# Will this change to a Trainium2 kernel pass its check?

The kernel runs 3 model parts in a row (nomic, lumina, bloom560) on the 8 cores of one Trainium2 chip. It is written with Tile and Bass and kept as a source tree under src/, which a build step joins into one file. The check builds it, runs it in the instruction-level simulator with the race detector on, and compares the outputs with a reference. The source before the change passes.

## The change

~~~diff
--- a/src/common/attention.py
+++ b/src/common/attention.py
@@ -7,31 +7,31 @@
 from src.common.sems import Count, Ring, Slot
 MAXROW = slice(64, 65)
 LAG = 2
-WIDE = (0, 2, 4)
-PRODUCTS = (6, 7)
 def constants(KT, QT, V):
     return [(KT[64:128, :, :], -1.0), (QT[64:128, :, :], 0.0), (V[:, :, :, 64:128], 1.0)]
 class Attention:
-    def __init__(self, core, name, small, region, sums_region, queries, unit, keys):
-        self.core, self.name, self.unit, self.keys = core, name, unit, keys
+    def __init__(self, core, name, small, regions, sums_region, queries, unit, keys, firsts, products):
+        self.core, self.name, self.unit, self.keys, self.firsts, self.banks = core, name, unit, keys, firsts, products
         self.tiles, self.query_tiles = keys // 128, queries // 128
         self.parts = ceil(keys / (2 * BANK))
         self.width = keys // (2 * self.parts)
         self.part = small.take(f"{name}_part", [128, 3, self.query_tiles, self.parts], F32)
         self.top = small.take(f"{name}_top", [128, 3, self.query_tiles], BF16)
-        self.probs = Ring(Slot(region.take(f"{name}_p{i}", [128, 2, unit], BF16)) for i in range(4))
+        self.probs = Ring(Slot(region.take(f"{name}_p{i}", [128, 2, unit], BF16)) for i, region in enumerate(regions))
         self.sums = Slot(sums_region.take(f"{name}_sums", [64, unit], F32))
         self.scaled, self.exps, self.products = [], {}, {}
     def bind(self, KT, QT, V, dest):
         self.KT, self.QT, self.V, self.dest = KT, QT, V, dest
-    def guard(self, fork):
+    def guard(self, fork, ready):
         with fork.body():
+            for m in ready:
+                m.wait(self.core.nc.tensor)
             self._maxima()
     def _maxima(self):
         core, pe, v, act = self.core, self.core.nc.tensor, self.core.nc.vector, self.core.nc.scalar
         pes, dves, acts = (Count(core.tc, f"{self.name}_max_{eng}") for eng in ("pe", "dve", "act"))
-        wide, rows = core.banks.wide(*WIDE), Ring(Slot(core.banks.slot[b].view) for b in PRODUCTS)
-        for slot, b in zip(rows.slots, PRODUCTS):
+        wide, rows = core.banks.wide(*self.firsts), Ring(Slot(core.banks.slot[b].view) for b in self.banks)
+        for slot, b in zip(rows.slots, self.banks):
             slot.give(*core.banks.slot[b].owed)
         for h in range(3):
             for q in range(self.query_tiles):
@@ -56,12 +56,14 @@
                 out, in_ = self.QT[MAXROW, h, 128 * first:128 * last], bank[0:1, 0:128 * (last - first)]
                 slot.give(acts.by(act.activation(out, in_, mybir.ActivationFunctionType.Copy)))
         acts.mark().wait(pe)
-    def run(self, units, beside=()):
-        self.units, n = units, self.tiles // 2
+    def run(self, units, valued, beside=(), on_dve=(), late=((), ())):
+        self.units, self.valued, self.on_dve, n = units, valued, on_dve, self.tiles // 2
         steps = [(u, s) for u in range(len(units)) for s in range(n)]
-        self.wide = self.core.banks.wide(*WIDE)
+        self.wide = self.core.banks.wide(*self.firsts)
         for i in range(len(steps) + LAG + 2):
             if i < len(steps):
+                for m in late[1] if steps[i] == (late[0], 0) else ():
+                    m.wait(self.core.nc.tensor)
                 self._scores(*steps[i])
             if LAG <= i < len(steps) + LAG:
                 self._product(*steps[i - LAG])
@@ -87,9 +89,10 @@
     def _product(self, u, s):
         core, h = self.core, self.units[u][0]
         p, mark = self.exps.pop((u, s))
-        bank = core.banks.slot[PRODUCTS[u % 2]]
+        bank = core.banks.slot[self.banks[u % 2]]
         ps = (bank.view if s else bank.take(core.nc.tensor))[:, 0:self.unit]
-        mark.wait(core.nc.tensor)
+        for m in (*(() if u or s else self.valued), mark):
+            m.wait(core.nc.tensor)
         for b in range(2):
             kt = 2 * s + b
             inst = core.nc.tensor.matmul(ps, lhsT=self.V[:, kt, h, :], rhs=p.view[:, b, :], start=kt == 0, stop=kt == self.tiles - 1)
@@ -97,10 +100,14 @@
         p.give(self.products[u])
     def _normalize(self, u):
         core, v, (h, j) = self.core, self.core.nc.vector, self.units[u]
-        bank, done, w = core.banks.slot[PRODUCTS[u % 2]], self.products.pop(u), self.unit
-        sums = self.sums.take(core.nc.scalar)[:, :]
-        ln = core.on_act(sums, bank.view[64:128, 0:w], "Ln", (done,))
-        core.on_act(sums, sums, "Exp", (ln,), scale=-1.0).wait(v)
+        bank, done, w = core.banks.slot[self.banks[u % 2]], self.products.pop(u), self.unit
+        sums = self.sums.take(v if u in self.on_dve else core.nc.scalar)[:, :]
+        if u in self.on_dve:
+            done.wait(v)
+            core.dve.by(v.reciprocal(sums, bank.view[64:128, 0:w])).wait(v)
+        else:
+            ln = core.on_act(sums, bank.view[64:128, 0:w], "Ln", (done,))
+            core.on_act(sums, sums, "Exp", (ln,), scale=-1.0).wait(v)
         mark = core.dve.by(v.tensor_mul(self.dest(h, slice(w * j, w * (j + 1))), bank.view[0:64, 0:w], sums))
         bank.give(mark)
         self.sums.give(mark)
--- a/src/lumina/attention.py
+++ b/src/lumina/attention.py
@@ -7,13 +7,13 @@
     return after[0]
 def bound(core):
     t = core.t
-    att = Attention(core, "l_att", t["small"], t["l_att_at"], t["l_att_at"], T, UNIT, T)
+    att = Attention(core, "l_att", t["small"], t["l_probs_at"], t["l_sums_at"], T, UNIT, T, (6, 4, 0), (2, 3))
     def dest(h, cols):
         return t["l_mixA"][64 * h:64 * (h + 1), cols] if h < 2 else t["l_mixB"][:, cols]
     att.bind(t["l_KT"], t["l_QT"], t["l_V"], dest)
     return att
-UNITS = [(h, j) for j in (1, 0) for h in range(2)] + [(2, 1), (2, 0)]
-ORDER = (range(4, 8), range(8, 12), range(2, 4), range(2))
+UNITS = [(h, j) for j in range(2) for h in range(2)] + [(2, 1), (2, 0)]
+ORDER = (range(8, 12), range(4, 8), range(2, 4), range(2))
 def send(core, exchange, scaled):
     t = core.t
     def single(slots):
@@ -24,6 +24,6 @@
     def pair(slots):
         return lambda r: [(r ^ s, t["l_mixT"][:, s if s > 3 else 8 + s, :], t["l_mixA"][:, BLOCK * s:BLOCK * (s + 1)]) for s in slots]
     far, near = range(4, 8), range(4)
-    moves = pair(far), pair(near), single(far), single(near)
+    moves = pair(near), pair(far), single(far), single(near)
     return [exchange.post(f"l_mix{i}", m, [scaled[last]]) for i, (m, last) in enumerate(zip(moves, (1, 3, 4, 5)))]
 
--- a/src/lumina/flow.py
+++ b/src/lumina/flow.py
@@ -13,16 +13,18 @@
 from src.lumina.config import EARLY, FT, KD, UNIT
 def layer(core, exchange, own, near, far, y_came):
     pe, v = core.nc.tensor, core.nc.vector
-    rope = Rope(core, core.t["l_rope_at"], UNIT, "pairs", core.banks.ring(0, 4, 5), core.banks.ring(2), core.banks.ring(1))
-    vring, tiles = core.banks.ring(3, 6, 7), iter(range(8))
+    rope = Rope(core, core.t["l_rope_at"], UNIT, "pairs", core.banks.ring(0, 4, 5), core.banks.ring(2, 3), core.banks.ring(1))
+    vring, tiles, valued = core.banks.ring(6, 7), iter(range(8)), []
     att = l_att.bound(core)
     fork = Fork(core, core.t["l_bound"]["flag"][:, :], [core.l_bounded])
     jobs = [[l_qkv.job(core, kind, chunk) for kind in ("single", "keys", "queries")] for chunk in range(2)]
+    def value():
+        valued.append(l_qkv.value(core, vring, next(tiles)))
     def begin(chunk, first, *marks):
         for ms in (first, marks):
             for m in ms:
                 m.wait(pe)
-            l_qkv.value(core, vring, next(tiles))
+            value()
         rope.flush()
         for job in jobs[chunk]:
             rope.open(job)
@@ -30,26 +32,26 @@
     near[1].wait(pe)
     for job in jobs[0][:2]:
         rope.run(job)
-        l_qkv.value(core, vring, next(tiles))
+        value()
     rope.run(jobs[0][2])
     begin(1, [far[0]])
     far[1].wait(pe)
     for i, job in enumerate(jobs[1]):
         rope.run(job)
         if i < 2:
-            l_qkv.value(core, vring, next(tiles))
+            value()
+    keyed = core.dve.mark()
+    while len(valued) < 8:
+        value()
     turned = rope.flush()
-    for b in tiles:
-        l_qkv.value(core, vring, b)
-    turned.wait(pe)
     for m in far:
         m.wait(v)
-    core.l_padded.wait(pe)
-    core.act.mark().wait(pe)
+    for m in (core.l_padded, keyed):
+        m.wait(pe)
     b_cache.values(core, core.now())
-    att.guard(fork)
+    att.guard(fork, [turned])
     gates = [partial(l_out.gate, core, k) for ks in l_att.ORDER for k in ks]
-    scaled = att.run(l_att.UNITS, [[], *(gates[3 * i:3 * i + 3] for i in range(4))])
+    scaled = att.run(l_att.UNITS, valued, [[], *(gates[3 * i:3 * i + 3] for i in range(4))], late=(2, [turned]))
     arrived, attended = l_att.send(core, exchange, scaled), core.now()
     x2 = l_out.project(core, arrived)
     projected = core.pe.mark()
--- a/src/lumina/inputs.py
+++ b/src/lumina/inputs.py
@@ -21,7 +21,7 @@
 def out_projection(core, after):
     def load(rows, k, first):
         core.stream.load(f"l_wo{k}", core.t["l_wo"][rows, k, :], core.ins["lumina_w_o"][bass.ds(first, rows.stop - rows.start), :], after)
-    for k, s in enumerate((4, 5, 6, 7, 0, 1, 2, 3)):
+    for k, s in (*zip(range(4, 8), range(4)), *zip(range(4), range(4, 8))):
         load(slice(0, 128), 4 + k, xored(core.pid >> 1, s // 2) * 384 + ((core.pid + s % 2) & 1) * 192)
     for g in (2, 3, 0, 1):
         for i in range(2):
--- a/src/lumina/out_proj.py
+++ b/src/lumina/out_proj.py
@@ -3,6 +3,7 @@
 from src.common.norms import scaled, scales
 from src.lumina.attention import ORDER
 from src.lumina.config import BLOCK, D, EPS, KD, NEXT, QUARTER
+OUT, TURNED = (0, 1, 4, 5), (6, 7, 2, 3)
 def gate(core, k):
     wo, v = core.t["l_wo"], core.nc.vector
     core.stream.need(v, f"l_wo{k}")
@@ -10,7 +11,7 @@
 def project(core, arrived):
     t, pe, v = core.t, core.nc.tensor, core.nc.vector
     quarters = [slice(QUARTER * q, QUARTER * (q + 1)) for q in range(4)]
-    banks = [core.banks.slot[q].take(pe)[:, 0:QUARTER] for q in range(4)]
+    banks = [core.banks.slot[b].take(pe)[:, 0:QUARTER] for b in OUT]
     for q, ps in enumerate(banks):
         at = QUARTER * q % (D // 2)
         accumulate(core, ps, [(core.c["ident"], t["n_y_main"][:, at:at + QUARTER])], stop=False)
@@ -31,7 +32,8 @@
     for m in arrived:
         m.left.wait(core.nc.scalar)
     for q, ps in enumerate(banks):
-        core.banks.slot[q].give(*core.banks.slot[q].owed, core.on_act(core.t["l_x2"][:, QUARTER * q:QUARTER * (q + 1)], ps, "Copy"))
+        bank = core.banks.slot[OUT[q]]
+        bank.give(*bank.owed, core.on_act(core.t["l_x2"][:, QUARTER * q:QUARTER * (q + 1)], ps, "Copy"))
 def normalize(core, banks):
     t, pe, v = core.t, core.nc.tensor, core.nc.vector
     mo, flat = t["l_mo"][1], t["l_modT"][:, :, :].rearrange("p r m -> p (r m)")
@@ -40,8 +42,8 @@
     turned, n = [], KD // 4
     for q, x2 in enumerate(banks):
         mark = scaled(core, mo, 128, t["l_xn2"][:, QUARTER * q:QUARTER * (q + 1)], x2, moved, q % 2)
-        core.banks.slot[q].give(mark)
-        bank = core.banks.slot[4 + q]
+        core.banks.slot[OUT[q]].give(mark)
+        bank = core.banks.slot[TURNED[q]]
         ps = half_words(bank.take(pe))[:, 0:n * BLOCK].rearrange("p (k c) -> p k c", c=BLOCK)
         mark.wait(pe)
         turned.append((bank, ps, core.pe.by(transposes(core, [(ps[:, i, :], t["l_xn2"][:, 128 * (n * q + i):128 * (n * q + i + 1)]) for i in range(n)]))))
--- a/src/lumina/plan.py
+++ b/src/lumina/plan.py
@@ -27,7 +27,8 @@
     Region(core, P_WORK, S, (N_FIN, N_FIN)).take("l_xn", [128, D // 2], BF16)
     Region(core, P_MOD, P_WORK, (N_FIN, L_QKV)).take("l_xnT", [128, 8, KX, BLOCK], BF16)
     core.t["l_rope_at"] = Region(core, P_WORK, P_TABLES, (L_QKV, L_QKV))
-    core.t["l_att_at"] = Region(core, P_WORK, P_WORK + 12800, (L_ATT, L_ATT))
+    at = W + 9 * 6144, F1 + 6144, P_WORK, P_WORK + 3072, P_WORK + 9216
+    *core.t["l_probs_at"], core.t["l_sums_at"] = [Region(core, a, a + 2048, (L_ATT, L_ATT)) for a in at]
     o = Region(core, P_WORK, P_WORK + 10400, (L_OUT, L_OUT))
     o.take("l_xn2", [128, D], BF16)
     o.at += 3072
--- a/src/lumina/qkv.py
+++ b/src/lumina/qkv.py
@@ -25,5 +25,7 @@
     ps = bank.take(pe)[:, 0:64 * HEADS]
     accumulate(core, ps, [(t["l_xnT"][:, b, k, :], t["l_wf"][:, k, 384:576]) for k in range(KX)], stop=False)
     done = core.pe.by(accumulate(core, ps, [(t["l_ones"][:, :], t["l_vbias"][:, :])], start=False))
-    bank.give(copy_out(core, b % 2 or b > 3, t["l_V"][:, b, :, 0:64], ps.rearrange("p (h e) -> p h e", e=64), done))
+    mark = copy_out(core, b % 2 or b > 3, t["l_V"][:, b, :, 0:64], ps.rearrange("p (h e) -> p h e", e=64), done)
+    bank.give(mark)
+    return mark
 
--- a/src/nomic/attention.py
+++ b/src/nomic/attention.py
@@ -10,7 +10,7 @@
     return mark
 def bound(core):
     t = core.t
-    att = Attention(core, "n_att", t["n_att_at"], t["n_att_at"], t["n_sums_at"], OWN, UNIT, T)
+    att = Attention(core, "n_att", t["n_att_at"], [t["n_att_at"]] * 4, t["n_sums_at"], OWN, UNIT, T, (0, 2, 4), (6, 7))
     def dest(h, cols):
         return t["n_mixA"][64 * h:64 * (h + 1), cols] if h < 2 else t["n_mixB"][:, cols]
     att.bind(t["n_KT"], t["n_QT"], t["n_V"], dest)
--- a/src/nomic/bound.py
+++ b/src/nomic/bound.py
@@ -16,11 +16,11 @@
         mark = self.core.on_act(sq.view[:, :], ps, "Square")
         self.waiting.append((job.kinds, sq, mark))
         return mark
-    def sums(self):
+    def sums(self, but=0):
         core, pe = self.core, self.core.nc.tensor
         if self.at == {"q": 0, "k": KEYS}:
             self.bank.take(pe)
-        while self.waiting:
+        while len(self.waiting) > but:
             kinds, sq, mark = self.waiting.pop(0)
             mark.wait(pe)
             for first in PLACES:
--- a/src/nomic/flow.py
+++ b/src/nomic/flow.py
@@ -44,7 +44,6 @@
     came = prep.share_x(core, exchange, [core.dve.mark(), core.act.mark()])
     n_qkv.gather_single(core)
     ready = [prep.tables(core, side) for side in range(2)]
-    n_bound.stretch(core)
     bulk(core, came)
     lengths = n_bound.Lengths(core, core.t["n_squares_at"], core.banks.slot[4])
     rope = Rope(core, core.t["n_rope_at"], UNIT, "halves", core.banks.ring(0, 1), core.banks.ring(2), lengths=lengths)
@@ -65,13 +64,17 @@
     for i, job in enumerate(jobs[2:]):
         if i == 1:
             came.wait(pe)
-        lengths.sums()
+        if i == 0:
+            lengths.sums(1)
         rope.run(job, 1)
         if i == 0:
             prep.turn_tables(core, core.banks.ring(6, 7), 1, ready[1])
             core.act.mark().wait(v)
+        if i == 1:
+            n_bound.stretch(core)
         if i % 2 == 0:
             n_qkv.value(core, vring, next(tiles))
+        lengths.sums(1)
     n_qkv.value(core, vring, next(tiles))
     lengths.sums()
     longest = lengths.longest()
@@ -79,18 +82,17 @@
     n_qkv.value(core, vring, next(tiles))
     decided = n_bound.decide(core, core.banks.slot[6], [longest])
     for kt in tiles:
-        n_qkv.value(core, vring, kt)
+        valued = n_qkv.value(core, vring, kt)
     turned.wait(pe)
     came.left.wait(v)
     core.padded.wait(pe)
     fork = Fork(core, core.t["n_bound"]["flag"][:, :], [decided])
     free = [*core.now(), came.left]
     n_in.up(core, free)
+    small(core)
     l_in.modulation(core)
-    small(core)
-    core.act.mark().wait(pe)
-    att.guard(fork)
-    arrived = n_att.send(core, exchange, att.run(n_att.UNITS))
+    att.guard(fork, [])
+    arrived = n_att.send(core, exchange, att.run(n_att.UNITS, [valued], on_dve=range(5)))
     core.stream.quiet(arrived[-1])
     n_in.down(core, free)
     l_in.tables(core)
@@ -112,10 +114,10 @@
             core.l_bounded = l_bound.stretch(core)
             core.l_bounded.wait(v)
             core.l_spread = l_prep.spread(core)
-        if m == 9:
-            core.l_bounded = l_bound.decide(core, core.banks.slot[2], core.l_bounded)
         if m == 10:
             l_prep.turn(core, core.banks.ring(0, 1), core.l_spread)
+        if m == 11:
+            core.l_bounded = l_bound.decide(core, core.banks.slot[2], core.l_bounded)
     hid = n_ffn.hidden(core, marks, came, between)
     b_cache.load_keys(core, [core.pe.mark()])
     main_came = n_ffn.sibling(core, exchange, hid)
--- a/src/nomic/qkv.py
+++ b/src/nomic/qkv.py
@@ -30,5 +30,7 @@
     ps = bank.take(pe)[:, 0:64 * HEADS]
     side, at = kt // 5, 128 * (kt % 5)
     done = core.pe.by(accumulate(core, ps, [(t["n_xT"][:, side, k, at:at + 128], t["n_wqkv"][:, 2, k, :]) for k in range(KD)]))
-    bank.give(core.on_act(t["n_V"][:, kt, :, 0:64], ps.rearrange("p (h e) -> p h e", e=64), "Copy", (done,)))
+    mark = core.on_act(t["n_V"][:, kt, :, 0:64], ps.rearrange("p (h e) -> p h e", e=64), "Copy", (done,))
+    bank.give(mark)
+    return mark
 
~~~

## Review

The diff replaces the region l_att_at in src/lumina/plan.py by five small regions at W + 9 * 6144, F1 + 6144, P_WORK, P_WORK + 3072 and P_WORK + 9216. Which other tiles are placed at those addresses, and in which phases do they live?

~~~text
$ cat -n src/lumina/plan.py | sed -n '1,70p'
1	from src.common.arena import Region
2	from src.common.core import BF16, F32
3	from src.common.layout import END, F1, F2, FFN_STATE, KEYS, P, P_FOLDED, P_MOD, P_TABLES, P_WORK, S, W, WO
4	from src.common.norms import Moments
5	from src.common.stages import L_ATT, L_FFN, L_FIN, L_OUT, L_QKV, N_ATT, N_FFN, N_FIN, N_OUT, N_PREP, N_QKV
6	from src.lumina import bound
7	from src.lumina.config import BLOCK, D, EARLY, FT, HEADS, KD, KX, MODS, NEXT, PAIR, T
8	def place(core, low):
9	    w = Region(core, W, W + 9 * 6144, (L_QKV, L_FFN))
10	    for i in range(9):
11	        w.take(f"l_kept{i}" if i < 2 else f"l_unit{i - 2}", [128, 3072], BF16)
12	    w = Region(core, FFN_STATE + 18432, F2, (L_FFN, L_FFN))
13	    for i in range(7, 10):
14	        w.take(f"l_unit{i}", [128, 3072], BF16)
15	    Region(core, WO, F2, (L_QKV, L_OUT)).take("l_wo", [128, KD, D], BF16)
16	    Region(core, P, P_FOLDED, (N_PREP, N_FFN)).take("l_wraw", [128, 3, KD, 64 * HEADS], BF16)
17	    Region(core, P_FOLDED, P_MOD, (N_FFN, L_QKV)).take("l_wf", [128, KX, 3 * 64 * HEADS], BF16)
18	    Region(core, P_MOD, P_TABLES, (N_PREP, N_OUT)).take("l_wmod", [128, KD, MODS * 128], BF16)
19	    low.take("l_cs", [128, 2, T // 128, 32], BF16)
20	    e = Region(core, P_TABLES, S, (N_PREP, N_ATT))
21	    e.take("l_nat", [128, T // 128, 256], BF16, (N_PREP, N_FFN))
22	    Region(core, P_TABLES, S, (N_FIN, L_ATT)).take("l_m2", [128, D], BF16)
23	    e.life = (N_QKV, L_QKV)
24	    e.take("l_tabT", [128, 2, T], BF16)
25	    low.take("l_m5", [128, D], BF16)
26	    Region(core, P_WORK, S, (N_FFN, N_FFN)).take("l_fold", [128, 2, 3, 64 * HEADS], F32)
27	    Region(core, P_WORK, S, (N_FIN, N_FIN)).take("l_xn", [128, D // 2], BF16)
28	    Region(core, P_MOD, P_WORK, (N_FIN, L_QKV)).take("l_xnT", [128, 8, KX, BLOCK], BF16)
29	    core.t["l_rope_at"] = Region(core, P_WORK, P_TABLES, (L_QKV, L_QKV))
30	    core.t["l_att_at"] = Region(core, P_WORK, P_WORK + 12800, (L_ATT, L_ATT))
31	    o = Region(core, P_WORK, P_WORK + 10400, (L_OUT, L_OUT))
32	    o.take("l_xn2", [128, D], BF16)
33	    o.at += 3072
34	    Region(core, o.at, S, (L_FIN, L_FIN)).take("l_gated_y", [128, 512], F32)
35	    o.take("l_h2T_own", [128, KD, BLOCK], BF16, (L_OUT, L_FFN))
36	    e = Region(core, P + 16384, P_WORK, (L_OUT, L_FIN))
37	    e.take("l_h2b", [128, KD, NEXT], BF16)
38	    e.take("l_x2b", [128, 8, NEXT], F32)
39	    e.take("l_bparts", [128, 1024], BF16)
40	    e.take("b_oparts", [128, 1024], BF16)
41	    e.take("l_x2b_own", [128, 8, NEXT], F32)
42	    e.take("l_h2b_own", [128, KD, NEXT], BF16)
43	    e.life = (L_FFN, L_FIN)
44	    e.take("l_hidb", [128, EARLY, NEXT], BF16)
45	    e.take("l_silu", [128, 2, PAIR + NEXT], BF16)
46	    core.t["spare"] = e
47	    s = Region(core, S, END, (N_PREP, L_FIN))
48	    s.take("l_scond", [128, KD], BF16)
49	    s.take("l_modc", [128, MODS], F32)
50	    s.take("l_modT", [128, 8, MODS], F32)
51	    s.take("l_plus", [128, 2, KD], F32)
52	    s.take("l_modb", [128, 8 * MODS], BF16)
53	    s.take("l_bias", [128, 2, 3], F32)
54	    s.take("l_vbias", [1, 64 * HEADS], BF16)
55	    s.take("l_ones", [1, 128], BF16)
56	    core.t["l_mo"] = [Moments(s, f"l_mo{i}", 4) for i in range(2)]
57	    core.t["small"] = s
58	    bound.place(core, s)
59	    a = Region(core, F2, P, (L_QKV, L_ATT))
60	    a.take("l_KT", [128, HEADS, T], BF16)
61	    a.take("l_QT", [128, HEADS, T], BF16)
62	    a.take("l_V", [128, T // 128, HEADS, 128], BF16)
63	    a.life = (L_ATT, L_OUT)
64	    a.take("l_mixA", [128, T], BF16)
65	    a.take("l_mixB", [64, T], BF16)
66	    Region(core, F1 + 3072, WO, (L_QKV, L_OUT)).take("l_mixT", [128, KD, BLOCK], BF16)
67	    b = Region(core, F2, P, (L_OUT, L_FIN))
68	    b.take("l_x2", [128, D], F32)
69	    b.life = (L_OUT, L_FFN)
70	    b.take("l_h2T", [128, KD, BLOCK], BF16)
~~~

plan.py line 29 gives l_rope_at the start P_WORK in L_QKV, line 66 puts l_mixT at F1 + 3072, and line 9 ends the kept units at W + 9 * 6144. Whether l_mixT shares bytes with the new probs is not decided there. What addresses does src/common/layout.py, imported in line 3, give to W, F1, WO, P_WORK and P_TABLES?

~~~text
$ cat -n src/common/layout.py | sed -n '1,60p'
1	LOW, W, A, F1, WO, F2, P, S, END = 16512, 26624, 70400, 101248, 109568, 146432, 169728, 226304, 229368
2	P_FOLDED = P + 13824
3	P_MOD = P_FOLDED + 6912
4	P_WORK = P_MOD + 12288
5	P_TABLES = P_MOD + 27648
6	FFN_STATE = WO
7	KEYS = F1 - 16384
~~~

layout.py gives W 26624, F1 101248, WO 109568 and KEYS F1 - 16384 = 84864, so the first probs tile fills 81920 to 83968, below KEYS, and the second 107392 to 109440, below WO. The last three tiles start at P_WORK, P_WORK + 3072 and P_WORK + 9216, inside the rope region, which starts at P_WORK. Which tiles does the Rope of the diff place there, and when are they freed and flushed?

~~~text
$ cat -n src/common/rope.py | sed -n '1,80p'
1	from src.common.core import BF16, F32
2	from src.common.mm import accumulate
3	from src.common.sems import Ring, Slot
4	class Job:
5	    def __init__(self, parts, cos, sin, dests, norm=None, kinds=""):
6	        self.parts, self.cos, self.sin, self.dests, self.norm, self.kinds = parts, cos, sin, dests, norm, kinds
7	class Norm:
8	    def __init__(self, bias, gain, gained, eps):
9	        self.bias, self.gain, self.gained, self.eps = bias, gain, gained, eps
10	class Rope:
11	    def __init__(self, core, region, width, swap, banks_in, banks_swap, banks_norm=None, lengths=None):
12	        self.core, self.width, self.swap, self.lengths = core, width, core.c[swap], lengths
13	        self.raw = Ring(Slot(region.take(f"rope_raw{i}", [128, width], BF16)) for i in range(3))
14	        self.part = Ring(Slot(region.take(f"rope_part{i}", [128, 2, width], BF16)) for i in range(2))
15	        self.banks_in, self.banks_swap, self.banks_norm = banks_in, banks_swap, banks_norm
16	        if banks_norm:
17	            self.square = Ring(Slot(region.take(f"rope_sq{i}", [128, width], BF16)) for i in range(2))
18	            self.inv = Ring(Slot((region.take(f"rope_ln{i}", [128, width], F32), region.take(f"rope_inv{i}", [128, width], BF16))) for i in range(2))
19	        self.pending, self.opened = [], {}
20	    def run(self, job, lag=1):
21	        self.project(job)
22	        while len(self.pending) > lag:
23	            self._turn(*self.pending.pop(0))
24	    def flush(self):
25	        while self.pending:
26	            self._turn(*self.pending.pop(0))
27	        return self.core.dve.mark()
28	    def open(self, job):
29	        bank = self.banks_in.next()
30	        ps = bank.take(self.core.nc.tensor)[:, 0:self.width]
31	        self.opened[id(job)] = bank, ps
32	        take, pairs = job.parts[0]
33	        accumulate(self.core, take(ps), pairs)
34	    def project(self, job):
35	        core, n = self.core, self.width
36	        if id(job) not in self.opened:
37	            self.open(job)
38	        bank, ps = self.opened.pop(id(job))
39	        for take, pairs in job.parts[1:]:
40	            accumulate(core, take(ps), pairs)
41	        done = core.pe.by(core.last_matmul)
42	        raw = self.raw.next()
43	        raw.take(core.nc.scalar)
44	        if job.norm:
45	            copied = core.on_act(raw.view[:, :], ps, "Identity", (done,), scale=job.norm.gain, bias=job.norm.gained)
46	            sq = self.square.next()
47	            sq.take(core.nc.scalar)
48	            squared = core.on_act(sq.view[:, :], ps, "Square", bias=job.norm.bias)
49	            bank.give(squared)
50	        else:
51	            sq = squared = None
52	            copied = core.on_act(raw.view[:, :], ps, "Copy", (done,))
53	            bank.give(self.lengths.square(job, ps))
54	        self.pending.append((job, raw, copied, sq, squared))
55	    def _scale(self, job, sq, squared):
56	        core, n = self.core, self.width
57	        bank = self.banks_norm.next()
58	        ps = bank.take(core.nc.tensor)[:, 0:n]
59	        squared.wait(core.nc.tensor)
60	        summed = core.pe.by(accumulate(core, ps, [(core.c["heads"], sq.view[:, :])]))
61	        sq.give(summed)
62	        slot = self.inv.next()
63	        ln, inv = slot.take(core.nc.scalar)
64	        mark = core.on_act(ln[:, :], ps, "Ln", (summed,), scale=1.0 / 64, bias=core.c[f"eps{job.norm.eps}"])
65	        bank.give(mark)
66	        return slot, inv, core.on_act(inv[:, :], ln[:, :], "Exp", (mark,), scale=-0.5)
67	    def _turn(self, job, raw, copied, sq, squared):
68	        core, n, v = self.core, self.width, self.core.nc.vector
69	        bank = self.banks_swap.next()
70	        ps = bank.take(core.nc.tensor)[:, 0:n]
71	        copied.wait(core.nc.tensor)
72	        swapped = core.pe.by(accumulate(core, ps, [(self.swap, raw.view[:, :])]))
73	        if job.norm:
74	            slot, inv, inverted = self._scale(job, sq, squared)
75	        part = self.part.next()
76	        part.take(v)
77	        copied.wait(v)
78	        core.dve.by(v.tensor_mul(part.view[:, 0, :], raw.view[:, :], job.cos))
79	        swapped.wait(v)
80	        both = core.dve.by(v.tensor_mul(part.view[:, 1, :], ps, job.sin))
~~~

rope.py lines 13-18 place three raws, two parts, two squares and two ln and inv pairs in that order; flush turns what is pending and returns a vector mark. The last query job may overlap the first attention units, as the diff's late argument suggests. In src/common/attention.py, which waits precede the first scores, exps and products?

~~~text
$ cat -n src/common/attention.py | sed -n '28,107p'
28	        with fork.body():
29	            self._maxima()
30	    def _maxima(self):
31	        core, pe, v, act = self.core, self.core.nc.tensor, self.core.nc.vector, self.core.nc.scalar
32	        pes, dves, acts = (Count(core.tc, f"{self.name}_max_{eng}") for eng in ("pe", "dve", "act"))
33	        wide, rows = core.banks.wide(*WIDE), Ring(Slot(core.banks.slot[b].view) for b in PRODUCTS)
34	        for slot, b in zip(rows.slots, PRODUCTS):
35	            slot.give(*core.banks.slot[b].owed)
36	        for h in range(3):
37	            for q in range(self.query_tiles):
38	                for p in range(self.parts):
39	                    slot = wide.next()
40	                    pair = slot.take(pe)
41	                    for b in range(2):
42	                        at = (2 * p + b) * self.width
43	                        inst = accumulate(core, pair[:, b, 0:self.width], [(self.QT[:, h, 128 * q:128 * (q + 1)], self.KT[:, h, at:at + self.width])])
44	                    pes.by(inst).wait(v)
45	                    slot.give(dves.by(v.tensor_reduce(self.part[:, h, q, p:p + 1], pair[:, :, 0:self.width], mybir.AxisListType.XY, mybir.AluOpType.max)))
46	            dves.mark().wait(v)
47	            dves.by(v.tensor_reduce(self.top[:, h, :], self.part[:, h, :, :], mybir.AxisListType.X, mybir.AluOpType.max)).wait(pe)
48	            for first in range(0, self.query_tiles, BANK // 128):
49	                last = min(first + BANK // 128, self.query_tiles)
50	                slot = rows.next()
51	                bank = slot.take(pe)
52	                for q in range(first, last):
53	                    at = 128 * (q - first)
54	                    inst = pe.matmul(bank[0:1, at:at + 128], lhsT=self.top[:, h, q:q + 1], rhs=core.c["ident"], start=True, stop=True)
55	                pes.by(inst).wait(act)
56	                out, in_ = self.QT[MAXROW, h, 128 * first:128 * last], bank[0:1, 0:128 * (last - first)]
57	                slot.give(acts.by(act.activation(out, in_, mybir.ActivationFunctionType.Copy)))
58	        acts.mark().wait(pe)
59	    def run(self, units, beside=()):
60	        self.units, n = units, self.tiles // 2
61	        steps = [(u, s) for u in range(len(units)) for s in range(n)]
62	        self.wide = self.core.banks.wide(*WIDE)
63	        for i in range(len(steps) + LAG + 2):
64	            if i < len(steps):
65	                self._scores(*steps[i])
66	            if LAG <= i < len(steps) + LAG:
67	                self._product(*steps[i - LAG])
68	            u, s = divmod(i - LAG - 1, n)
69	            if s == n - 1 and u >= 0:
70	                self._normalize(u)
71	                for f in beside[u] if u < len(beside) else ():
72	                    f()
73	        self.core.banks.unwide(self.wide)
74	        return self.scaled
75	    def _scores(self, u, s):
76	        core, (h, j) = self.core, self.units[u]
77	        slot = self.wide.next()
78	        pair = slot.take(core.nc.tensor)
79	        for b in range(2):
80	            kt = 2 * s + b
81	            inst = accumulate(core, pair[:, b, 0:self.unit], [(self.KT[:, h, 128 * kt:128 * (kt + 1)], self.QT[:, h, self.unit * j:self.unit * (j + 1)])])
82	        p, done = self.probs.next(), core.pe.by(inst)
83	        p.take(core.nc.scalar)
84	        mark = core.on_act(p.view[:, :, :], pair[:, :, 0:self.unit], "Exp", (done,), scale=SCALE)
85	        slot.give(mark)
86	        self.exps[u, s] = p, mark
87	    def _product(self, u, s):
88	        core, h = self.core, self.units[u][0]
89	        p, mark = self.exps.pop((u, s))
90	        bank = core.banks.slot[PRODUCTS[u % 2]]
91	        ps = (bank.view if s else bank.take(core.nc.tensor))[:, 0:self.unit]
92	        mark.wait(core.nc.tensor)
93	        for b in range(2):
94	            kt = 2 * s + b
95	            inst = core.nc.tensor.matmul(ps, lhsT=self.V[:, kt, h, :], rhs=p.view[:, b, :], start=kt == 0, stop=kt == self.tiles - 1)
96	        self.products[u] = core.pe.by(inst)
97	        p.give(self.products[u])
98	    def _normalize(self, u):
99	        core, v, (h, j) = self.core, self.core.nc.vector, self.units[u]
100	        bank, done, w = core.banks.slot[PRODUCTS[u % 2]], self.products.pop(u), self.unit
101	        sums = self.sums.take(core.nc.scalar)[:, :]
102	        ln = core.on_act(sums, bank.view[64:128, 0:w], "Ln", (done,))
103	        core.on_act(sums, sums, "Exp", (ln,), scale=-1.0).wait(v)
104	        mark = core.dve.by(v.tensor_mul(self.dest(h, slice(w * j, w * (j + 1))), bank.view[0:64, 0:w], sums))
105	        bank.give(mark)
106	        self.sums.give(mark)
107	        self.scaled.append(mark)
~~~

attention.py lines 75-86 order scores, then exp with its slot take, and line 92 lets the product wait for the exp; the added marks reach those lines only through wait, take and give. Where are Ring, Slot, Count, wait, take, wide, Fork and next defined?

~~~text
$ grep -rnE 'class |def (wait|take|give|wide|unwide|ring|next|body|mark|by|on_act|now|copy_out|need)\b|Region\(' src/common
src/common/params.py:4:class Params:
src/common/arena.py:5:class Arena:
src/common/arena.py:18:class Region:
src/common/arena.py:21:    def take(self, name, shape, dtype, life=None):
src/common/core.py:7:class Core:
src/common/core.py:28:    def now(self):
src/common/core.py:43:    def on_act(self, out, in_, func="Copy", after=(), **kw):
src/common/banks.py:5:class Banks:
src/common/banks.py:9:    def ring(self, *numbers):
src/common/banks.py:11:    def wide(self, *firsts):
src/common/banks.py:17:    def unwide(self, ring):
src/common/stream.py:2:class Stream:
src/common/stream.py:23:    def need(self, eng, *names):
src/common/consts.py:43:    staged = _load(core, Region(core, STAGING, STAGING + 2560, (N_PREP, N_PREP)), "const", narrow, core.stream)
src/common/rope.py:4:class Job:
src/common/rope.py:7:class Norm:
src/common/rope.py:10:class Rope:
src/common/fork.py:3:class Fork:
src/common/fork.py:13:    def body(self):
src/common/attention.py:14:class Attention:
src/common/exchange.py:14:class Post:
src/common/exchange.py:56:class Chore:
src/common/exchange.py:65:class Exchange:
src/common/sems.py:1:class Mark:
src/common/sems.py:4:    def wait(self, eng):
src/common/sems.py:6:class Count:
src/common/sems.py:11:    def by(self, inst, step=1):
src/common/sems.py:15:    def mark(self):
src/common/sems.py:17:    def wait(self, eng, n):
src/common/sems.py:22:class Slot:
src/common/sems.py:25:    def take(self, *engs):
src/common/sems.py:30:    def give(self, *marks):
src/common/sems.py:32:class Ring:
src/common/sems.py:35:    def next(self):
src/common/glu.py:63:def copy_out(core, on_act, out, ps, done):
src/common/norms.py:2:class Moments:
~~~

The grep places the classes Mark, Count, Slot and Ring in src/common/sems.py, at lines 1, 6, 22 and 32. The diff waits for turned first inside the fork body, in guard, and again in run; whether a wait is remembered was not shown. Does Count.wait at line 17 skip a wait that was already issued for the same engine, and what does Slot.take wait for?

~~~text
$ cat -n src/common/sems.py | sed -n '1,45p'
1	class Mark:
2	    def __init__(self, count, n):
3	        self.count, self.n = count, n
4	    def wait(self, eng):
5	        self.count.wait(eng, self.n)
6	class Count:
7	    every = []
8	    def __init__(self, tc, name):
9	        self.name, self.sem, self.n, self.passed = name, tc.alloc_semaphore(name), 0, {}
10	        Count.every.append(self)
11	    def by(self, inst, step=1):
12	        inst.then_inc(self.sem, step)
13	        self.n += step
14	        return Mark(self, self.n)
15	    def mark(self):
16	        return Mark(self, self.n)
17	    def wait(self, eng, n):
18	        key = str(eng.engine)
19	        if n > self.passed.get(key, 0):
20	            eng.wait_ge(self.sem, n)
21	            self.passed[key] = n
22	class Slot:
23	    def __init__(self, view):
24	        self.view, self.owed = view, []
25	    def take(self, *engs):
26	        for mark in self.owed:
27	            for eng in engs:
28	                mark.wait(eng)
29	        return self.view
30	    def give(self, *marks):
31	        self.owed = list(marks)
32	class Ring:
33	    def __init__(self, slots):
34	        self.slots, self.turn = list(slots), 0
35	    def next(self):
36	        slot = self.slots[self.turn % len(self.slots)]
37	        self.turn += 1
38	        return slot
~~~

Yes: sems.py lines 19-21 skip a wait whose number is already in passed for that engine, and Slot.take waits for each owed mark. A wait for turned recorded inside the conditional body could thus suppress the later one in run. Does Fork.body in src/common/fork.py, named by the grep at line 13, restore passed when the body ends?

~~~text
$ cat -n src/common/fork.py | sed -n '1,50p'
1	from contextlib import contextmanager
2	from src.common.sems import Count
3	class Fork:
4	    def __init__(self, core, flag, ready):
5	        self.nc = core.nc
6	        engines = [core.nc.tensor, core.nc.scalar, core.nc.vector]
7	        for eng in engines:
8	            for m in ready:
9	                m.wait(eng)
10	        self.value = core.nc.values_load(flag, engines=[eng.engine for eng in engines], min_val=0, max_val=1,
11	                                         skip_runtime_bounds_check_because="a comparison made it 0 or 1")
12	    @contextmanager
13	    def body(self):
14	        before = [(c, dict(c.passed)) for c in Count.every]
15	        with self.nc.If(self.value > 0):
16	            yield
17	        for c, passed in before:
18	            c.passed = passed
~~~

Yes: fork.py lines 14-18 save passed and put it back, so the wait in run survives. Open: the neighbours of 81920 to 83968 and 107392 to 109440, the DVE's first write of n_sums_at, and banks and squares in the nomic part. Which regions lie in A, W, KEYS and F1, and with which lives?

~~~text
$ grep -rnE 'Region\(core, (W|A|F1|KEYS|LOW)\b|Region\(core, [^P]*(F1|WO|KEYS)\b|\.life = |assert |raise |n_sums_at|n_squares_at|Ring\(Slot\(.*(wide|for b|for f|sq|region)|self\.view\[|def (wide|unwide)|l_kept|b_values' src
src/bloom/plan.py:7:    Region(core, KEYS, F1, (L_QKV, B_ATT)).take("b_KT", [128, B, PAST], BF16)
src/bloom/plan.py:9:    Region(core, WO, WO + 18432, (N_FIN, N_FIN)).take("b_K", [128, B, 2, 256], BF16)
src/bloom/plan.py:16:    Region(core, F1, WO, (L_FFN, END)).take("b_wd", [128, FT, D], BF16)
src/bloom/plan.py:21:    s.life = (L_FFN, END)
src/bloom/plan.py:23:    r.life = (N_PREP, END)
src/schedule.py:34:    region = Region(core, LOW, W, (N_PREP, END))
src/common/params.py:37:        assert k + n <= count
src/common/params.py:41:        assert k + n <= count
src/common/arena.py:7:        assert nc.sbuf_base <= LOW, nc.sbuf_base
src/common/arena.py:11:        assert BASE <= lo and hi <= TOP, (name, lo, hi)
src/common/arena.py:14:            assert hi <= lo2 or hi2 <= lo or last < first2 or last2 < first, f"{name} and {other} share bytes and stages"
src/common/arena.py:20:        self.core, self.at, self.hi, self.life = core, lo, hi, life
src/common/arena.py:24:        assert self.at <= self.hi, f"{name} ends at {self.at}, the region at {self.hi}"
src/common/banks.py:11:    def wide(self, *firsts):
src/common/banks.py:17:    def unwide(self, ring):
src/common/rope.py:13:        self.raw = Ring(Slot(region.take(f"rope_raw{i}", [128, width], BF16)) for i in range(3))
src/common/rope.py:14:        self.part = Ring(Slot(region.take(f"rope_part{i}", [128, 2, width], BF16)) for i in range(2))
src/common/rope.py:17:            self.square = Ring(Slot(region.take(f"rope_sq{i}", [128, width], BF16)) for i in range(2))
src/common/rope.py:18:            self.inv = Ring(Slot((region.take(f"rope_ln{i}", [128, width], F32), region.take(f"rope_inv{i}", [128, width], BF16))) for i in range(2))
src/common/attention.py:22:        self.probs = Ring(Slot(region.take(f"{name}_p{i}", [128, 2, unit], BF16)) for i in range(4))
src/common/attention.py:33:        wide, rows = core.banks.wide(*WIDE), Ring(Slot(core.banks.slot[b].view) for b in PRODUCTS)
src/common/exchange.py:21:            assert self._even(), (self.came, self.own)
src/common/topology.py:14:            assert masks[i], (rank, targets)
src/nomic/flow.py:49:    lengths = n_bound.Lengths(core, core.t["n_squares_at"], core.banks.slot[4])
src/nomic/bound.py:11:        self.ring = Ring(Slot(r.take(f"n_square{i}", [128, UNIT], BF16)) for i, r in enumerate(regions))
src/nomic/plan.py:8:    w = Region(core, W, A, (N_PREP, N_FFN))
src/nomic/plan.py:15:    u = Region(core, WO, F2, (N_ATT, N_FFN))
src/nomic/plan.py:18:    a = Region(core, A, F1, (N_PREP, N_FIN))
src/nomic/plan.py:29:    e = Region(core, F1, F2 + 1024, (N_PREP, N_QKV))
src/nomic/plan.py:33:    core.t["n_squares_at"] = [Region(core, e.at + at, e.at + at + 640, (N_QKV, N_QKV)) for at in (4608, 6144)]
src/nomic/plan.py:42:    core.t["n_sums_at"] = Region(core, k.at, P, (N_QKV, N_ATT))
src/nomic/plan.py:43:    f = Region(core, F1, WO, (N_FIN, L_OUT))
src/nomic/plan.py:46:    f.life = (N_OUT, N_OUT)
src/nomic/plan.py:56:    h.life = (N_FIN, N_FIN)
src/nomic/attention.py:13:    att = Attention(core, "n_att", t["n_att_at"], t["n_att_at"], t["n_sums_at"], OWN, UNIT, T)
src/build.py:87:            assert isinstance(n.ctx, ast.Load) and n.lineno == n.end_lineno, f"{at}: not supported"
src/lumina/plan.py:9:    w = Region(core, W, W + 9 * 6144, (L_QKV, L_FFN))
src/lumina/plan.py:11:        w.take(f"l_kept{i}" if i < 2 else f"l_unit{i - 2}", [128, 3072], BF16)
src/lumina/plan.py:15:    Region(core, WO, F2, (L_QKV, L_OUT)).take("l_wo", [128, KD, D], BF16)
src/lumina/plan.py:23:    e.life = (N_QKV, L_QKV)
(47 lines in all)
~~~

The first 40 of 47 lines put a region A to F1 with life N_PREP to N_FIN and a region F1 to WO with life N_FIN to L_OUT in src/nomic/plan.py, and arena.py line 14 asserts on shared bytes and stages; wide was located at banks.py line 11 but its body is unread. Which tiles of these regions cover 81920 and 107392, and what lay at n_sums_at earlier?

~~~text
$ cat -n src/nomic/plan.py | sed -n '1,66p'
1	from src.common.arena import Region
2	from src.common.core import BF16, F32
3	from src.common.layout import A, F1, F2, P, P_FOLDED, P_MOD, W, WO
4	from src.common.norms import Moments
5	from src.common.stages import L_OUT, N_ATT, N_FFN, N_FIN, N_OUT, N_PREP, N_QKV
6	from src.nomic.config import BLOCK, D, FT, HEADS, KD, OWN, REST, T, UNIT
7	def place(core):
8	    w = Region(core, W, A, (N_PREP, N_FFN))
9	    w.take("n_wqkv", [128, 3, KD, 64 * HEADS], BF16, (N_PREP, N_QKV))
10	    w.take("n_wo", [128, KD, D], BF16, (N_PREP, N_OUT))
11	    w.take("n_wg", [128, KD, FT * 128], BF16)
12	    Region(core, P_FOLDED, P_MOD, (N_PREP, N_QKV)).take("n_wB", [128, KD, 128], BF16)
13	    s = Region(core, w.at, A, (N_QKV, N_ATT))
14	    core.t["n_att_at"] = s
15	    u = Region(core, WO, F2, (N_ATT, N_FFN))
16	    u.take("n_wu", [128, KD, FT * 128], BF16)
17	    u.take("n_wd", [128, FT, D], BF16)
18	    a = Region(core, A, F1, (N_PREP, N_FIN))
19	    a.take("n_rows", [128, 4, D], BF16)
20	    a.take("n_x_main", [128, D], BF16, (N_PREP, N_OUT))
21	    a.take("n_x_rest", [REST, D], BF16, (N_PREP, N_OUT))
22	    core.t["n_mo"] = [Moments(a, f"n_mo{i}", 2) for i in range(2)]
23	    a.take("n_mixT", [128, KD, BLOCK], BF16, (N_ATT, N_OUT))
24	    a.take("n_mixA", [128, OWN], BF16, (N_ATT, N_OUT))
25	    a.take("n_mixB", [64, OWN], BF16, (N_ATT, N_OUT))
26	    a.take("n_x1_main", [128, D], BF16, (N_OUT, N_FIN))
27	    a.take("n_x1T", [128, 2, KD, BLOCK], BF16, (N_OUT, N_FFN))
28	    a.take("n_rs_main", [128, D], BF16, (N_FFN, N_FIN))
29	    e = Region(core, F1, F2 + 1024, (N_PREP, N_QKV))
30	    e.take("n_xT", [128, 2, KD, OWN], BF16)
31	    e.take("n_tabT", [128, 2, T], BF16)
32	    core.t["n_rope_at"] = Region(core, e.at, e.at + 4608, (N_QKV, N_QKV))
33	    core.t["n_squares_at"] = [Region(core, e.at + at, e.at + at + 640, (N_QKV, N_QKV)) for at in (4608, 6144)]
34	    e.take("n_x_nat", [128, 10, D + 256], BF16, (N_PREP, N_PREP))
35	    e.at += 1024 + 2560
36	    e.take("n_cs", [128, 2, 10, 32], BF16, (N_PREP, N_PREP))
37	    k = Region(core, F2 + 1024, P, (N_PREP, N_ATT))
38	    k.take("n_KT", [128, HEADS, T], BF16)
39	    k.take("n_QT", [128, HEADS, OWN], BF16)
40	    k.take("n_V", [128, T // 128, HEADS, 128], BF16)
41	    k.take("n_stretch", [128, 2, 320], BF16, (N_PREP, N_QKV))
42	    core.t["n_sums_at"] = Region(core, k.at, P, (N_QKV, N_ATT))
43	    f = Region(core, F1, WO, (N_FIN, L_OUT))
44	    f.take("n_y_main", [128, D], BF16)
45	    f.take("n_y_rest", [REST, D], BF16)
46	    f.life = (N_OUT, N_OUT)
47	    f.take("n_xhat_main", [128, D], BF16)
48	    f.take("n_xhat_rest", [REST, D], BF16)
49	    h = Region(core, F2, P, (N_FFN, N_FFN))
50	    h.take("n_silu", [128, 2, UNIT], BF16)
51	    h.take("n_hidT", [128, FT, UNIT], BF16, (N_FFN, N_FIN))
52	    h.take("n_part_main", [128, D], BF16, (N_FFN, N_FIN))
53	    h.take("n_part_rest", [2 * REST, D], BF16, (N_FFN, N_FIN))
54	    h.take("n_rs_rest", [REST, D], BF16, (N_FFN, N_FIN))
55	    h.take("n_x1_rest", [REST, D], BF16, (N_OUT, N_FIN))
56	    h.life = (N_FIN, N_FIN)
57	    h.take("n_mid_main", [128, D], F32)
58	    h.take("n_mid_rest", [REST, D], F32)
~~~

plan.py lines 18-28 end region A in N_FIN, and n_sums_at starts behind n_stretch; banks.py stays unread. Only two squares exist at line 33, and n_stretch lives to N_QKV. In src/nomic/bound.py, do sums(1) and the moved stretch respect the squares and their sources?

~~~text
$ cat -n src/nomic/bound.py | sed -n '1,72p'
1	from concourse import mybir
2	from src.common import bound
3	from src.common.core import BF16
4	from src.common.sems import Ring, Slot
5	from src.nomic.config import UNIT
6	PLACES = (0, 96, 192)
7	KEYS = 64
8	class Lengths:
9	    def __init__(self, core, regions, bank):
10	        self.core, self.bank, self.waiting = core, bank, []
11	        self.ring = Ring(Slot(r.take(f"n_square{i}", [128, UNIT], BF16)) for i, r in enumerate(regions))
12	        self.at = {"q": 0, "k": KEYS}
13	    def square(self, job, ps):
14	        sq = self.ring.next()
15	        sq.take(self.core.nc.scalar)
16	        mark = self.core.on_act(sq.view[:, :], ps, "Square")
17	        self.waiting.append((job.kinds, sq, mark))
18	        return mark
19	    def sums(self):
20	        core, pe = self.core, self.core.nc.tensor
21	        if self.at == {"q": 0, "k": KEYS}:
22	            self.bank.take(pe)
23	        while self.waiting:
24	            kinds, sq, mark = self.waiting.pop(0)
25	            mark.wait(pe)
26	            for first in PLACES:
27	                ends = []
28	                for kind in kinds:
29	                    ends.append(self.at[kind])
30	                    self.at[kind] += 1
31	                out = self.bank.view[:, ends[0]:ends[1] + 1:ends[1] - ends[0]]
32	                inst = pe.matmul(out, lhsT=sq.view[:, first:first + 128], rhs=core.c["heads"][:, 0:65:64], start=True, stop=True)
33	            self.summed = core.pe.by(inst)
34	            sq.give(self.summed)
35	    def longest(self):
36	        core, v, columns = self.core, self.core.nc.vector, self.core.t["n_bound"]["columns"]
37	        self.summed.wait(v)
38	        for i, (kind, first) in enumerate((("q", 0), ("k", KEYS))):
39	            mark = core.dve.by(v.tensor_reduce(columns[:, i:i + 1], self.bank.view[:, first:self.at[kind]], mybir.AxisListType.X, mybir.AluOpType.max))
40	        self.bank.give(mark)
41	        return mark
42	def stretch(core):
43	    t = core.t
44	    flat = t["n_cs"][:, :, :, :].rearrange("p n t c -> p n (t c)")
45	    bound.stretch(core, t["n_bound"]["columns"][:, 2:3], t["n_stretch"][:, :, :], flat[:, 0, :], flat[:, 1, :])
46	def decide(core, bank, ready):
47	    t = core.t["n_bound"]
48	    bound.across(core, t, bank, 3, ready)
49	    tops = t["tops"]
50	    return bound.decide(core, t, tops[:, 2:3], tops[:, 0:1], tops[:, 1:2])
~~~

With one square left waiting, bound.py lines 13-34 reuse the older, already given one of two; stretch reads n_cs, whose later writers were not shown. The diff moves output projection banks to 0, 1, 4, 5, 6, 7, 2, 3. In src/lumina/flow.py, how many values are made, and does work between project and normalize take those banks?

~~~text
$ cat -n src/lumina/flow.py | sed -n '14,90p'
14	def layer(core, exchange, own, near, far, y_came):
15	    pe, v = core.nc.tensor, core.nc.vector
16	    rope = Rope(core, core.t["l_rope_at"], UNIT, "pairs", core.banks.ring(0, 4, 5), core.banks.ring(2), core.banks.ring(1))
17	    vring, tiles = core.banks.ring(3, 6, 7), iter(range(8))
18	    att = l_att.bound(core)
19	    fork = Fork(core, core.t["l_bound"]["flag"][:, :], [core.l_bounded])
20	    jobs = [[l_qkv.job(core, kind, chunk) for kind in ("single", "keys", "queries")] for chunk in range(2)]
21	    def begin(chunk, first, *marks):
22	        for ms in (first, marks):
23	            for m in ms:
24	                m.wait(pe)
25	            l_qkv.value(core, vring, next(tiles))
26	        rope.flush()
27	        for job in jobs[chunk]:
28	            rope.open(job)
29	    begin(0, own, near[0])
30	    near[1].wait(pe)
31	    for job in jobs[0][:2]:
32	        rope.run(job)
33	        l_qkv.value(core, vring, next(tiles))
34	    rope.run(jobs[0][2])
35	    begin(1, [far[0]])
36	    far[1].wait(pe)
37	    for i, job in enumerate(jobs[1]):
38	        rope.run(job)
39	        if i < 2:
40	            l_qkv.value(core, vring, next(tiles))
41	    turned = rope.flush()
42	    for b in tiles:
43	        l_qkv.value(core, vring, b)
44	    turned.wait(pe)
45	    for m in far:
46	        m.wait(v)
47	    core.l_padded.wait(pe)
48	    core.act.mark().wait(pe)
49	    b_cache.values(core, core.now())
50	    att.guard(fork)
51	    gates = [partial(l_out.gate, core, k) for ks in l_att.ORDER for k in ks]
52	    scaled = att.run(l_att.UNITS, [[], *(gates[3 * i:3 * i + 3] for i in range(4))])
53	    arrived, attended = l_att.send(core, exchange, scaled), core.now()
54	    x2 = l_out.project(core, arrived)
55	    projected = core.pe.mark()
56	    core.stream.quiet(*arrived)
57	    b_cache.up(core, attended)
58	    b_cache.down(core, [projected, y_came.left])
59	    marks = l_out.normalize(core, x2)
60	    came, next_came = l_out.share(core, exchange, marks)
61	    l_out.keep(core, arrived, x2)
62	    joined = l_out.join(core, came, next_came)
63	    b_att.prepare(core)
64	    core.stream.quiet(came, next_came)
65	    core.l_units.load(3, [projected])
66	    b_att.loads(core)
67	    b_cache.projections(core, [*core.now(), y_came.left])
68	    l_ffn.start(core)
69	    l_ffn.first(core, core.l_units, marks, came, next_came)
70	    x2_came = l_out.share_x2(core, exchange)
71	    joined.wait(pe)
72	    l_ffn.hidden(core, core.l_units, range(2, EARLY))
73	    parts_came = l_ffn.early(core, exchange, core.dve.mark())
74	    core.stream.quiet(parts_came)
75	    core.l_units.load(2)
76	    steps = bloom.layer(core, exchange, parts_came, x2_came)
77	    between = lambda: next(steps, None)
78	    hid = l_ffn.hidden(core, core.l_units, range(6, FT), between)
79	    hid.wait(pe)
80	    states, pieces = [], len(l_ffn.PIECES)
81	    for q in range(pieces):
82	        while len(states) < min(pieces, max(q + 2, 3)):
83	            states.append(l_ffn.sibling(core, exchange, len(states), between))
84	        l_fin.piece(core, exchange, *l_ffn.own(core, states[q], between))
85	    for _ in steps:
86	        pass
87	    b_out.total(core, core.b_came)
~~~

flow.py makes all eight values before keyed (two in each begin, two beside each chunk's jobs) and none after, and lines 54-61 as printed name no bank themselves. Open: decide moves from m == 9 to m == 11 on bank 2. Up to which m do the loops call between, and which rings do the nomic steps around it use?

~~~text
$ grep -rnE 'between\b|\bm ==|for m, |for m in range|\bFT =|\bFT,.*= |nomic.*banks|def hidden|class Glu|l_bounded|act\.mark\(\)\.wait|banks\.ring\((0|2)|slot\[2\]' src
src/bloom/config.py:3:FT = FF // 8 // 128
src/bloom/out.py:38:    for m in range(FT):
src/bloom/out.py:51:    mark = two_halves(core, core.side.next(), B, [t["b_hid"][:, m, :] for m in range(FT)],
src/bloom/out.py:52:                      lambda cols: [t["b_wd"][:, m, cols] for m in range(FT)], t["b_parts"][0:B, :])
src/common/consts.py:12:    for m in range(128):
src/common/glu.py:2:def tile(core, gate, up, rhs, width, silu, dests, between=lambda: None):
src/common/glu.py:11:        between()
src/common/glu.py:13:        between()
src/nomic/config.py:8:FT = FF // 2 // 128
src/nomic/flow.py:50:    rope = Rope(core, core.t["n_rope_at"], UNIT, "halves", core.banks.ring(0, 1), core.banks.ring(2), lengths=lengths)
src/nomic/flow.py:58:    prep.turn_tables(core, core.banks.ring(2, 3), 0, ready[0])
src/nomic/flow.py:72:            core.act.mark().wait(v)
src/nomic/flow.py:91:    core.act.mark().wait(pe)
src/nomic/flow.py:109:    def between(m):
src/nomic/flow.py:110:        fold.between(m)
src/nomic/flow.py:111:        if m == 8:
src/nomic/flow.py:112:            core.l_bounded = l_bound.stretch(core)
src/nomic/flow.py:113:            core.l_bounded.wait(v)
src/nomic/flow.py:115:        if m == 9:
src/nomic/flow.py:116:            core.l_bounded = l_bound.decide(core, core.banks.slot[2], core.l_bounded)
src/nomic/flow.py:117:        if m == 10:
src/nomic/flow.py:118:            l_prep.turn(core, core.banks.ring(0, 1), core.l_spread)
src/nomic/flow.py:119:    hid = n_ffn.hidden(core, marks, came, between)
src/nomic/flow.py:134:    banks, turned = core.banks.ring(2, 3, 4), []
src/nomic/ffn.py:15:def hidden(core, ready, came, between):
src/nomic/ffn.py:21:    mark = first_tiles(core, core.banks.ring(4, 5, 6, 7, 0, 1, 2, 3), [_tile(core, m) for m in range(FIRST)], parts, silu)
src/nomic/ffn.py:23:    for m in range(FIRST, FT):
src/nomic/ffn.py:25:        between(m)
src/build.py:68:        self.imports = list(dict.fromkeys([m for m, _, _ in self.names.values()] + list(self.modules.values())))
src/lumina/config.py:7:FT = FF // 2 // 128
src/lumina/flow.py:16:    rope = Rope(core, core.t["l_rope_at"], UNIT, "pairs", core.banks.ring(0, 4, 5), core.banks.ring(2), core.banks.ring(1))
src/lumina/flow.py:19:    fork = Fork(core, core.t["l_bound"]["flag"][:, :], [core.l_bounded])
src/lumina/flow.py:48:    core.act.mark().wait(pe)
src/lumina/flow.py:77:    between = lambda: next(steps, None)
src/lumina/flow.py:78:    hid = l_ffn.hidden(core, core.l_units, range(6, FT), between)
src/lumina/flow.py:83:            states.append(l_ffn.sibling(core, exchange, len(states), between))
src/lumina/flow.py:84:        l_fin.piece(core, exchange, *l_ffn.own(core, states[q], between))
src/lumina/fold.py:12:    def between(self, m):
src/lumina/fold.py:14:        if m == self.FIRST:
src/lumina/fold.py:46:    gains = [core.params.col(f"l_gain{m}") for m in range(3)]
(54 lines in all)
~~~

The grep shows src/nomic/ffn.py lines 23-25 calling between for m from FIRST to FT - 1, and FT as FF // 2 // 128; the value of FF was not printed, so m == 11 being reached stays likely, not proved. The bodies of wide, small and the end of _turn also remain unread. Does the changed kernel pass the check?

## Verdict

1. Outside the conditional body, lumina attention no longer waits for the last query job before its first scores; flow.py line 44 ordered that before. Now keyed does so up to the fifth job, and turned is awaited at unit 2, whose queries are the second half.
2. The weightiest risk is probs over live rope tiles. With width 512, rope.py lines 13-18 give raw2 at 2048, part1 at 5120, square1 at 8192 and ln1 at 12288 from P_WORK to the sixth job. The new tiles fill 0-2048, 3072-5120 and 9216-11264, hence raw0, raw1, part0 and ln0, freed by the fifth job. Closed, given that _turn ends on the vector engine (likely).
3. The other two probs fill 81920-83968 and 107392-109440; the printed plans end region A in N_FIN and l_mixT at 107392. Late readers of A are likely ordered by the exchanges.
4. Count.wait skips repeats, but fork.py lines 14-18 restore passed, so the wait inside the body does not suppress the later one.
5. Eight value marks guard the first product instead of the scalar mark.
6. sums(1) leaves one of two squares waiting, so each reused square was given.
7. Bank numbers in out_proj stay disjoint between OUT and TURNED; ORDER, moves and loads agree.
8. Open: whether m == 11 is reached (FF unread), the bodies of small and wide, and n_cs writers before stretch. These likely hold.

Forecast: passes.

## The check

~~~text
tile_stack_nomic_lumina_bloom560.py: 54 modules, 2450 lines
Relative error of output 0 in the simulator: 4.432e-03
Relative error of output 1 in the simulator: 5.052e-03
Relative error of output 2 in the simulator: 6.678e-03
1 passed
~~~

## What the pass rests on

The check printed 1 passed with three relative errors, which does not show why. The late wait is the candidate: whether it alone orders the last query write before unit 2 depends on what the end of _turn, unread so far, gives to the swap bank. Which marks and which engine end _turn, and when is the bank released?

~~~text
$ cat -n src/common/rope.py | sed -n '67,100p'
67	    def _turn(self, job, raw, copied, sq, squared):
68	        core, n, v = self.core, self.width, self.core.nc.vector
69	        bank = self.banks_swap.next()
70	        ps = bank.take(core.nc.tensor)[:, 0:n]
71	        copied.wait(core.nc.tensor)
72	        swapped = core.pe.by(accumulate(core, ps, [(self.swap, raw.view[:, :])]))
73	        if job.norm:
74	            slot, inv, inverted = self._scale(job, sq, squared)
75	        part = self.part.next()
76	        part.take(v)
77	        copied.wait(v)
78	        core.dve.by(v.tensor_mul(part.view[:, 0, :], raw.view[:, :], job.cos))
79	        swapped.wait(v)
80	        both = core.dve.by(v.tensor_mul(part.view[:, 1, :], ps, job.sin))
81	        bank.give(both)
82	        raw.give(both)
83	        both.wait(v)
84	        one, two, last = part.view[:, 0, :], part.view[:, 1, :], v.tensor_add
85	        if job.norm:
86	            core.dve.by(v.tensor_add(one, one, two)).wait(v)
87	            inverted.wait(v)
88	            two, last = inv, v.tensor_mul
89	        for rows, dest in job.dests:
90	            mark = core.dve.by(last(dest, one[rows, :], two[rows, :]))
91	        if job.norm:
92	            slot.give(mark)
93	        part.give(mark)
~~~

Between the scores of unit 1 and the first scores of unit 2, which waits does the tensor engine carry in src/common/attention.py besides late?

~~~text
$ cat -n src/common/attention.py | sed -n '56,116p'
56	                out, in_ = self.QT[MAXROW, h, 128 * first:128 * last], bank[0:1, 0:128 * (last - first)]
57	                slot.give(acts.by(act.activation(out, in_, mybir.ActivationFunctionType.Copy)))
58	        acts.mark().wait(pe)
59	    def run(self, units, valued, beside=(), on_dve=(), late=((), ())):
60	        self.units, self.valued, self.on_dve, n = units, valued, on_dve, self.tiles // 2
61	        steps = [(u, s) for u in range(len(units)) for s in range(n)]
62	        self.wide = self.core.banks.wide(*self.firsts)
63	        for i in range(len(steps) + LAG + 2):
64	            if i < len(steps):
65	                for m in late[1] if steps[i] == (late[0], 0) else ():
66	                    m.wait(self.core.nc.tensor)
67	                self._scores(*steps[i])
68	            if LAG <= i < len(steps) + LAG:
69	                self._product(*steps[i - LAG])
70	            u, s = divmod(i - LAG - 1, n)
71	            if s == n - 1 and u >= 0:
72	                self._normalize(u)
73	                for f in beside[u] if u < len(beside) else ():
74	                    f()
75	        self.core.banks.unwide(self.wide)
76	        return self.scaled
77	    def _scores(self, u, s):
78	        core, (h, j) = self.core, self.units[u]
79	        slot = self.wide.next()
80	        pair = slot.take(core.nc.tensor)
81	        for b in range(2):
82	            kt = 2 * s + b
83	            inst = accumulate(core, pair[:, b, 0:self.unit], [(self.KT[:, h, 128 * kt:128 * (kt + 1)], self.QT[:, h, self.unit * j:self.unit * (j + 1)])])
84	        p, done = self.probs.next(), core.pe.by(inst)
85	        p.take(core.nc.scalar)
86	        mark = core.on_act(p.view[:, :, :], pair[:, :, 0:self.unit], "Exp", (done,), scale=SCALE)
87	        slot.give(mark)
88	        self.exps[u, s] = p, mark
89	    def _product(self, u, s):
90	        core, h = self.core, self.units[u][0]
91	        p, mark = self.exps.pop((u, s))
92	        bank = core.banks.slot[self.banks[u % 2]]
93	        ps = (bank.view if s else bank.take(core.nc.tensor))[:, 0:self.unit]
94	        for m in (*(() if u or s else self.valued), mark):
95	            m.wait(core.nc.tensor)
96	        for b in range(2):
97	            kt = 2 * s + b
98	            inst = core.nc.tensor.matmul(ps, lhsT=self.V[:, kt, h, :], rhs=p.view[:, b, :], start=kt == 0, stop=kt == self.tiles - 1)
99	        self.products[u] = core.pe.by(inst)
100	        p.give(self.products[u])
101	    def _normalize(self, u):
102	        core, v, (h, j) = self.core, self.core.nc.vector, self.units[u]
103	        bank, done, w = core.banks.slot[self.banks[u % 2]], self.products.pop(u), self.unit
104	        sums = self.sums.take(v if u in self.on_dve else core.nc.scalar)[:, :]
105	        if u in self.on_dve:
106	            done.wait(v)
107	            core.dve.by(v.reciprocal(sums, bank.view[64:128, 0:w])).wait(v)
108	        else:
109	            ln = core.on_act(sums, bank.view[64:128, 0:w], "Ln", (done,))
110	            core.on_act(sums, sums, "Exp", (ln,), scale=-1.0).wait(v)
111	        mark = core.dve.by(v.tensor_mul(self.dest(h, slice(w * j, w * (j + 1))), bank.view[0:64, 0:w], sums))
112	        bank.give(mark)
113	        self.sums.give(mark)
114	        self.scaled.append(mark)
~~~

The late argument is set in src/lumina/flow.py, whose changed lines stand so far only in the diff. How do the lines from keyed to att.run stand now, and is there another tensor-engine wait for turned outside the conditional body?

~~~text
$ cat -n src/lumina/flow.py | sed -n '36,58p'
36	    rope.run(jobs[0][2])
37	    begin(1, [far[0]])
38	    far[1].wait(pe)
39	    for i, job in enumerate(jobs[1]):
40	        rope.run(job)
41	        if i < 2:
42	            value()
43	    keyed = core.dve.mark()
44	    while len(valued) < 8:
45	        value()
46	    turned = rope.flush()
47	    for m in far:
48	        m.wait(v)
49	    for m in (core.l_padded, keyed):
50	        m.wait(pe)
51	    b_cache.values(core, core.now())
52	    att.guard(fork, [turned])
53	    gates = [partial(l_out.gate, core, k) for ks in l_att.ORDER for k in ks]
54	    scaled = att.run(l_att.UNITS, valued, [[], *(gates[3 * i:3 * i + 3] for i in range(4))], late=(2, [turned]))
55	    arrived, attended = l_att.send(core, exchange, scaled), core.now()
56	    x2 = l_out.project(core, arrived)
57	    projected = core.pe.mark()
58	    core.stream.quiet(*arrived)
~~~

rope.py line 81 releases the swap bank at both, before the destination writes of lines 89-90; in flow.py lines 43-54 only the body and late carry turned to the tensor engine. Open is how a missing order is judged. Does the library's race detector compare recorded order (clocks) or simulated times?

~~~text
$ grep -rnE 'RaceCondition|race_detect|vector.clock|happens.before' lib/concourse
(library or docs, not printed)
~~~

The grep names lib/concourse/race_detector.pyi, with RaceCondition at line 41 and text on unproved descriptors at line 141, but does not show how order is judged. Do the lines around 56 to 130 of that file describe ordering by semaphores, or by simulated times?

~~~text
$ cat -n lib/concourse/race_detector.pyi | sed -n '56,132p'
(library or docs, not printed)
~~~

race_detector.pyi describes clocks per engine that are also carried by remote transfers, so the detector likely judges recorded order, not simulated times; those lines did not state the rule. Outside the conditional body, the printed code leaves late as the wait for turned before the first scores of unit 2. Without it, does the check still find the last query write ordered with those scores?

The late wait makes the tensor engine wait for turned before the scores of unit 2, the first unit that reads the second half of l_QT. rope.py lines 89-90 write the last job's queries of that half on the vector engine in the final flush. keyed is taken before that flush, and the swap bank's mark both precedes those writes; the wait in guard lies in the conditional body. Without late, nothing read orders the vector writes with the tensor reads, so the race detector should stop the run there, even if the write is early enough in simulated time.

~~~diff
--- a/src/lumina/flow.py
+++ b/src/lumina/flow.py
@@ -51,7 +51,7 @@
     b_cache.values(core, core.now())
     att.guard(fork, [turned])
     gates = [partial(l_out.gate, core, k) for ks in l_att.ORDER for k in ks]
-    scaled = att.run(l_att.UNITS, valued, [[], *(gates[3 * i:3 * i + 3] for i in range(4))], late=(2, [turned]))
+    scaled = att.run(l_att.UNITS, valued, [[], *(gates[3 * i:3 * i + 3] for i in range(4))])
     arrived, attended = l_att.send(core, exchange, scaled), core.now()
     x2 = l_out.project(core, arrived)
     projected = core.pe.mark()
~~~

Data race: the run should end with RaceCondition between the vector engine's write of l_QT at rope.py line 90 and the tensor engine's score matmul of unit 2 in attention.py line 83.

~~~text
tile_stack_nomic_lumina_bloom560.py: 54 modules, 2450 lines
E   concourse.bass_interp.WorkerRaceCondition: Worker process crashed during simulation: 1 (exit code 1), 2 (exit code 1), 3 (exit code 1), 4 (exit code 1), 5 (exit code 1), 6 (exit code 1), 7 (exit code 1), 8 (exit code 1)
E   Worker 1 raised bass_rust.RaceCondition: Single-core race (core 0)
E   READ(timed_kernel/l_QT_193) without proper synchronization with prior op WRITE(timed_kernel/l_QT_193) which is DVE instruction #219, but this READ is only synchronized with DVE instructions through #217.
E   Prior Instruction I-2723 : DVE TensorTensor wait:S[act]>=150 out=[dt.bfloat16@timed_kernel/l_QT_193_set+512:[[3072, 64], [1, 512]]] in=[dt.bfloat16@timed_kernel/rope_part1_2420_set:[[1024, 64], [1, 512]], dt.bfloat16@timed_kernel/rope_inv1_2426_set:[[512, 64], [1, 512]]] op=AluOpType.mult  update:S[dve]++1 layer=timed_kernel
E   Current Instruction I-2970 :  PE Matmult out=[dt.float32@psum_all_set:[[4096, 128], [1, 512]]] in=[dt.bfloat16@timed_kernel/l_QT_193_set+512:[[3072, 128], [1, 512]], dt.bfloat16@timed_kernel/l_KT_192_set:[[3072, 128], [1, 128]]] start_tensor_calc=True stop_tensor_calc=True tile_size=(128, 128) tile_position=(0, 0)  layer=timed_kernel
E   Prior WRITE AP: PhysicalAccessPattern(ap=[[3072, 64], [1, 512]], offset=512, dtype=dt.bfloat16, dynamic_ap_info=None, memref='timed_kernel/l_QT_193', memsetref='timed_kernel/l_QT_193_set', shape_register=None, bass_ap=None)
E   Current READ AP: PhysicalAccessPattern(ap=[[3072, 128], [1, 512]], offset=512, dtype=dt.bfloat16, dynamic_ap_info=None, memref='timed_kernel/l_QT_193', memsetref='timed_kernel/l_QT_193_set', shape_register=None, bass_ap=None)
E   Shadow view of prior WRITE:1920
E   Shadow view of current READ:1937
E   Prior Instruction Traceback:
E     File "test_sim_stack_nomic_lumina_bloom560.py", line 1161, in test_tile_stack_nomic_lumina_bloom560
E       _rtest()
E     File "test_sim_stack_nomic_lumina_bloom560.py", line 867, in test_tile_stack_nomic_lumina_bloom560
E       _ret = tile_stack_nomic_lumina_bloom560_kernel(tc, ins, outs)
E     File "src/main.py:8, in tile_stack_nomic_lumina_bloom560_kernel
E       schedule__run(tc, ins, outs)
E     File "src/schedule.py:44, in schedule__run
E       lumina_flow__layer(core, exchange, *nomic_flow__layer(core, exchange))
E     File "src/lumina/flow.py:46, in lumina_flow__layer
E       turned = rope.flush()
E     File "src/common/rope.py:26, in flush
E       self._turn(*self.pending.pop(0))
E     File "src/common/rope.py:90, in _turn
E       mark = core.dve.by(last(dest, one[rows, :], two[rows, :]))
E   Current Instruction Traceback:
E     File "test_sim_stack_nomic_lumina_bloom560.py", line 1161, in test_tile_stack_nomic_lumina_bloom560
E       _rtest()
E     File "test_sim_stack_nomic_lumina_bloom560.py", line 867, in test_tile_stack_nomic_lumina_bloom560
E       _ret = tile_stack_nomic_lumina_bloom560_kernel(tc, ins, outs)
E     File "src/main.py:8, in tile_stack_nomic_lumina_bloom560_kernel
E       schedule__run(tc, ins, outs)
E     File "src/schedule.py:44, in schedule__run
E       lumina_flow__layer(core, exchange, *nomic_flow__layer(core, exchange))
E     File "src/lumina/flow.py:54, in lumina_flow__layer
E       scaled = att.run(lumina_attention__UNITS, valued, [[], *(gates[3 * i:3 * i + 3] for i in range(4))])
E     File "src/common/attention.py:67, in run
E       self._scores(*steps[i])
E     File "src/common/attention.py:83, in _scores
E       inst = common_mm__accumulate(core, pair[:, b, 0:self.unit], [(self.KT[:, h, 128 * kt:128 * (kt + 1)], self.QT[:, h, self.unit * j:self.unit * (j + 1)])])
E     File "src/common/mm.py:4, in common_mm__accumulate
E       inst = core.nc.tensor.matmul(out, lhsT=lhsT, rhs=rhs, start=start and i == 0, stop=stop and i == last, **kw)
E   caused by RuntimeError: in instruction I-2970: OpDebugInfo(OpDebugInfoData { op_name: None, tensorizer_id: None, filename: Some("tile_stack_nomic_lumina_bloom560.py"), lineno: Some(340), bass_funcname: Some("common_mm__accumulate"), kernel_name: Some("test_tile_stack_nomic_lumina_bloom560:timed_kernel"), 
E   (The other workers' errors are in this exception's `raised`, and on stderr.)
1 failed
~~~

## Why

In src/lumina/flow.py, late=(2, [turned]) makes the tensor engine wait on the semaphore dve before the first scores of unit 2, which read the second half of head 0 in l_QT. The final flush (src/common/rope.py line 90) writes those queries after keyed was marked. The changed kernel passed; with late alone removed, worker 1 raised RaceCondition: the matmul at src/common/attention.py line 83 was synchronized with DVE instructions only through #217, while the l_QT write was #219. The runs do not isolate the placement of the probs and sums tiles, the value marks or the nomic changes. In these runs, the kernel held where the tensor engine waited, outside the conditional body, for the final flush's l_QT writes before scores reading them, and failed where that wait was absent.

Read before the verdict: src/lumina/plan.py:1-70, src/common/layout.py:1-60, src/common/rope.py:1-80, src/common/attention.py:28-107, src/common/sems.py:1-45, src/common/fork.py:1-50, src/nomic/plan.py:1-66, src/nomic/bound.py:1-72, src/lumina/flow.py:14-90.
